# Will this change to a Trainium2 kernel pass its check?

The kernel runs 3 model parts in a row (bertl, mixerl, mpt1b) on the 8 cores of one Trainium2 chip. It is written with Tile and Bass and kept as a source tree under src/, which a build step joins into one file. The check builds it, runs it in the instruction-level simulator with the race detector on, and compares the outputs with a reference. The source before the change passes.

## The change

~~~diff
--- a/src/bertl/attention.py
+++ b/src/bertl/attention.py
@@ -71,8 +71,11 @@
             sums = [k.banks.single((128, 6, 65)) for _ in range(2)]
         yield from take(more, 1.0)
     yield from more
+    queries = qkv.project(k, "q", 1, 128, 512)
+    yield from take(queries, 1.4)
     yield softmax.tile_5(k, pT5, 0, 8)
     yield softmax.weigh_block(k, sums, blocks - 1, pT)
+    yield from queries
     yield softmax.tile_5(k, pT5, 8, 10)
     softmax.weigh_5(k, sums, pT5, 0, 8)
     softmax.divide(k, sums[0], mix[:, :, 0, :], 6)
@@ -82,28 +85,31 @@
     yield Done("mix0_sent")
     yield Done("mix0", 3.5, 1.8)
 def owners(k):
-    zeros, r = lambda: k.banks.pair()[:, 0, :], k.keep("rows0", oproj.Rows(k, 0))
+    r = oproj.Rows(k, 0)
+    yield qkv.augment(k, "q", 1, 128, 640)
+    for t in (1, 2, 3):
+        yield scores.one_tile(k, 1, scores.negated(k, 2), t)
+        k.warmer.emit(3)
     k["columns_b"].flip()
     yield Step(pe=0.1, v=0.3, slack=0.3)
-    yield from qkv.project(k, "q", 1, 128, 512)
-    yield qkv.augment(k, "q", 1, 128, 640)
-    for t in (1, 2):
-        yield scores.one_tile(k, 1, scores.negated(k, 2), t)
-        k.warmer.emit(3, zeros)
     yield Done("columns_b")
     yield Need("mix0")
     yield r.turn()
+    yield scores.one_tile(k, 1, scores.negated(k, 2), 4)
     for h in range(2):
-        yield scores.one_tile(k, 1, scores.negated(k, 2), 3 + h)
         yield from r.half(h)
     yield r.normalize()
     for h in range(2):
         yield scores.row(k, 2, (1, 5), h, "s", k.banks.misc)
-    yield Done("max_rest", 0.1)
     yield softmax.two_blocks(k, 0)
     yield softmax.two_blocks(k, 2)
     yield r.turn_back()
     yield from r.share(0)
+    for b in (4, 6, 8):
+        yield softmax.two_blocks(k, b)
+    yield from softmax.end(k)
+    for n in (1, 2):
+        yield from r.share(n)
 def take(steps, microseconds):
     for x in steps:
         yield x
--- a/src/bertl/config.py
+++ b/src/bertl/config.py
@@ -15,6 +15,6 @@
 SCALE = 0.125
 EPS = 1e-5
 HIDDEN_TILES = 4
-PARTS = ((0, 0, 3), (0, 3, 6), (1, 0, 4))
+PARTS = ((0, 0, 1), (0, 1, 3), (0, 3, 6), (1, 0, 4))
 WIDTHS = tuple((z - a) * OWN for _, a, z in PARTS)
 
--- a/src/bertl/ffn.py
+++ b/src/bertl/ffn.py
@@ -1,4 +1,4 @@
-from src.bertl.config import HIDDEN_TILES, K_STEPS, WIDTHS
+from src.bertl.config import HIDDEN_TILES, K_STEPS, PARTS, WIDTHS
 from src.common.exchange import to_owners
 from src.common.ffn import down_unit, up_unit
 from src.common.tokens import OWN
@@ -18,28 +18,28 @@
     return Done(f"b_{which}{n}", 2.6 if which == "first" else 6.0, 1.45 * (z - a))
 def lane_first(k):
     sends = {2: (0, 0, 3), 4: (1, 3, 5), 5: (2, 5, 6)}
-    for n in range(2):
+    for n, (_, a, z) in enumerate(PARTS[:-1]):
         yield Need(f"x1_{n}")
         k[f"x1_in{n}"].land()
         if n == 0:
             for b in ("hid", "part"):
                 k.keep(f"{b}_first", k.buf(f"{b}_first"))
         for h in range(HIDDEN_TILES):
-            yield from up_part(k, n, h, k["hid_first"], 3 * n)
-        for t in range(3 * n, 3 * n + 3):
+            yield from up_part(k, n, h, k["hid_first"], a)
+        for t in range(a, z):
             yield from down(k, "first", t, "vs")
             if t in sends:
                 yield send(k, "first", *sends[t])
     yield Done("first_done")
     put_off_down(k)
 def lane_rest(k):
-    yield Need("x1_2")
+    yield Need("x1_3")
     yield Need("b_first2")
-    k["x1_in2"].land()
+    k["x1_in3"].land()
     for b in ("hid", "part"):
         k.keep(f"{b}_rest", k.buf(f"{b}_rest"))
     for h in range(HIDDEN_TILES):
-        yield from up_part(k, 2, h, k["hid_rest"], 0, 4)
+        yield from up_part(k, 3, h, k["hid_rest"], 0, 4)
     for t in range(4):
         yield from down(k, "rest", t, "ss", 4)
     yield Need("m_crit_sent")
--- a/src/bertl/norm_m.py
+++ b/src/bertl/norm_m.py
@@ -11,7 +11,7 @@
     norm.affine(k, y0, v, mean, rstd, k["row_gm"][:rows, :], k["row_bm"][:rows, :], n2[:rows, :])
     return Step(v=4.2)
 def first(k):
-    yield Need("x1c1")
+    yield Need("x1c2")
     yield Need("first_done")
     total = OwnerSum(k, 96, 7)
     yield total.add_flipped(k["x1c"])
--- a/src/bertl/oproj.py
+++ b/src/bertl/oproj.py
@@ -45,9 +45,6 @@
     def share(self, n):
         _, a, z = PARTS[n]
         yield from share(self.k, n, self.normed[:, :, a * OWN : z * OWN], WIDTHS[n])
-def second_part(k):
-    yield Need("mix1_sent")
-    yield from k["rows0"].share(1)
 def rest(k):
     r = Rows(k, 1)
     yield Need("mix1")
@@ -56,7 +53,7 @@
         yield from r.half(h)
     yield r.normalize()
     yield r.turn_back()
-    yield from r.share(2)
+    yield from r.share(3)
 def share(k, n, normed, width):
     x1T, every = (k.keep(f"{b}{n}", k.buf(f"{b}{n}")) for b in ("x1T", "x1_all"))
     tmp = k.buf(f"x1_tmp{n}")
@@ -66,7 +63,7 @@
     k.keep(f"x1_in{n}", to_all(k, every.rearrange("p r j t -> p r (j t)"), x1T.rearrange("p j t -> p (j t)")))
     yield Done(f"x1_{n}_sent")
     yield Done(f"x1_{n}", 2.6, 1.2 + width * 0.075)
-    if n < 2:
+    if n < 3:
         x1c = k.keep("x1c", k.buf("x1c")) if n == 0 else k["x1c"]
         res = x1c[:, :, sum(WIDTHS[:n]) : sum(WIDTHS[: n + 1])]
     else:
--- a/src/bertl/plan.py
+++ b/src/bertl/plan.py
@@ -35,9 +35,9 @@
     "x_own": Buf((N + 1, 1024), "load", "ffn", slots=2),
     "n1": Buf((N, 1024), A, "ffn", slots=2),
     **{f"x1_tmp{n}": Buf((128, 8, w), A, "ffn", F32) for n, w in enumerate(WIDTHS)},
-    **{f"x1T{n}": Buf((128, 8, w), A, "p.up" if n == 2 else "norm") for n, w in enumerate(WIDTHS)},
+    **{f"x1T{n}": Buf((128, 8, w), A, "p.up" if n == 3 else "norm") for n, w in enumerate(WIDTHS)},
     "x1c": Buf((128, 8, OWNED[0]), A, "norm"),
-    **{f"x1_all{n}": Buf((128, 8, 8, w), "ffn" if n > 1 else A, "chan" if n == 2 else "ffn") for n, w in enumerate(WIDTHS)},
+    **{f"x1_all{n}": Buf((128, 8, 8, w), "ffn" if n > 2 else A, "chan" if n == 3 else "ffn") for n, w in enumerate(WIDTHS)},
     "w_up": Buf((128, 8, 512), "load", "chan"),
     "w_down": Buf((128, 4, 1024), "load", "chan"),
     "x1r": Buf((128, 8, OWNED[1]), A, "p.up"),
--- a/src/bertl/softmax.py
+++ b/src/bertl/softmax.py
@@ -1,7 +1,7 @@
 from concourse import mybir
 from src.bertl.config import HEAD, HEADS, SEG
 from src.bertl.mix import send
-from src.common.weave import Done, Hold, Need, Step
+from src.common.weave import Done, Step
 ALU, ACT = mybir.AluOpType, mybir.ActivationFunctionType
 HALF, KEYS = SEG // 2, 5
 BLOCKS = [(h, r) for h in range(HEADS) for r in range(KEYS)]
@@ -43,13 +43,9 @@
         k.nc.tensor.matmul(ps[:, c, :], lhsT=k["kA1"][:, h, r * 128 : (r + 1) * 128], rhs=k["qA1"][:, h, 128:], start=True, stop=True)
     k.nc.scalar.activation(out=pT[:, b : b + 2, :512], in_=ps, func=ACT.Exp)
     return Step(pe=0.54, s=1.07, slack=1.3)
-def rest(k):
-    yield Need("x1_0_sent")
+def end(k):
     pT, mix = k["pT_rest"], k.keep("mix1", k.buf("mix1"))
-    for b in range(4, len(BLOCKS), 2):
-        yield two_blocks(k, b)
     for h in range(HEADS):
-        yield Hold("misc", True)
         sums = k.banks.misc((128, 4, HEAD + 1))
         for t in range(4):
             for r in range(KEYS):
@@ -57,8 +53,8 @@
                 k.nc.tensor.matmul(sums[:, t, :], lhsT=lhs, rhs=k["vA1"][:, r, h, :], start=r == 0, stop=r == KEYS - 1)
         yield Step(pe=0.8)
         yield divide(k, sums, mix[:, :, h, :], 4)
-        yield Hold("misc", False)
+    k.warmer.emit(4)
     send(k, 1)
     yield Done("mix1_sent")
-    yield Done("mix1", 3.0, 1.2)
+    yield Done("mix1", 6.0, 1.2)
 
--- a/src/common/warm.py
+++ b/src/common/warm.py
@@ -1,6 +1,6 @@
 EVERY = 0.25
 MOST = 20
-SCORES, UNTIL = 20.0, 85.0
+SCORES, UNTIL = 66.0, 85.0
 class Warmer:
     def __init__(self, k):
         self.k, self.z = k, k.buf("zeros")
--- a/src/schedule.py
+++ b/src/schedule.py
@@ -1,5 +1,5 @@
 from concourse import mybir
-from src.bertl import attention, ffn as bffn, loads as bloads, norm_m, oproj, qkv, softmax
+from src.bertl import attention, ffn as bffn, loads as bloads, norm_m, oproj, qkv
 from src.common.outputs import Outgoing
 from src.common.warm import Warmer
 from src.common.weave import Alone, Done, Idle, Need, Weaver
@@ -16,7 +16,7 @@
     yield from pnorm.lane(k)
 def side_work(k):
     yield Need("columns_b")
-    yield Need("mix0_sent")
+    yield Need("mix1_sent")
     yield Idle("v")
     yield mloads.prepare(k)
     yield Idle("v")
@@ -58,7 +58,7 @@
         mloads.load_rest(k)
         Weaver(k.warmer).run([
             spine(k), tail(k), norm_m.rest(k), channel_ffn.finish(k, "rest"), outputs(k), mlp.finish(k),
-            Alone(attention.lane(k)), softmax.rest(k), oproj.second_part(k), oproj.rest(k), channel_ffn.lane(k, "crit"), channel_norm.residual(k),
+            Alone(attention.lane(k)), oproj.rest(k), channel_ffn.lane(k, "crit"), channel_norm.residual(k),
             side_work(k), pfold.lane(k), bffn.lane_first(k), bffn.lane_rest(k), channel_ffn.lane(k, "rest"), mlp.lane(k),
         ])
 
~~~

## Review

The first question is which files make up src/ and which of them hold the exchange, weave, bank and plan code that the change leans on.

~~~text
$ wc -l src/*
    1 src/NAME
  112 src/bertl/attention.py
   19 src/bertl/config.py
   47 src/bertl/ffn.py
   22 src/bertl/inputs.py
   28 src/bertl/loads.py
    5 src/bertl/mix.py
   34 src/bertl/norm_m.py
   75 src/bertl/oproj.py
   58 src/bertl/plan.py
   44 src/bertl/qkv.py
   69 src/bertl/scores.py
   63 src/bertl/softmax.py
  206 src/build.py
   56 src/common/arena.py
   13 src/common/banks.py
   17 src/common/columns.py
   27 src/common/consts.py
   31 src/common/exchange.py
   27 src/common/ffn.py
    8 src/common/flip.py
   12 src/common/mm.py
   28 src/common/norm.py
    5 src/common/order.py
   20 src/common/outputs.py
   30 src/common/pipeline.py
   32 src/common/program.py
   26 src/common/reduce.py
    4 src/common/routes.py
    5 src/common/rows.py
   43 src/common/stream.py
   13 src/common/tokens.py
   15 src/common/warm.py
   79 src/common/weave.py
   10 src/main.py
   45 src/mixerl/channel_ffn.py
   33 src/mixerl/channel_norm.py
    7 src/mixerl/config.py
   15 src/mixerl/fold.py
   24 src/mixerl/loads.py
   38 src/mixerl/plan.py
   30 src/mixerl/token_mix.py
   12 src/mixerl/token_norm.py
    8 src/mpt1b/config.py
   14 src/mpt1b/fold.py
   18 src/mpt1b/loads.py
   43 src/mpt1b/mlp.py
   17 src/mpt1b/norm.py
   14 src/mpt1b/plan.py
   16 src/plan.py
   63 src/schedule.py
 1681 total
~~~

The file list gives src/common/weave.py as 79 lines. This read asks how the Weaver orders Done, Need, Hold, Step, Alone and Idle, and how it fails when a name is needed but never done.

~~~text
$ cat -n src/common/weave.py | sed -n '1,79p'
1	from typing import NamedTuple
2	COLUMNS = 1900.0
3	TINY = 0.065
4	class Step(NamedTuple):
5	    pe: float = 0.0
6	    v: float = 0.0
7	    s: float = 0.0
8	    slack: float = 0.0
9	    lag: float = 0.0
10	class Need(NamedTuple):
11	    event: str
12	class Done(NamedTuple):
13	    event: str
14	    lag: float = 0.0
15	    net: float = 0.0
16	class Idle(NamedTuple):
17	    engine: str
18	class Hold(NamedTuple):
19	    kind: str
20	    on: bool
21	def mm(n, columns):
22	    return n * max(columns / COLUMNS, TINY)
23	class Alone(NamedTuple):
24	    work: object
25	class Lane:
26	    def __init__(self, work):
27	        self.alone = isinstance(work, Alone)
28	        self.work, self.ready, self.need, self.last = work.work if self.alone else work, 0.0, None, 0.0
29	class Weaver:
30	    def __init__(self, idle, begin=4.5, warm=17.0, slow=1.6):
31	        self.now, self.clock, self.events, self.net = begin, {"v": begin, "s": begin}, {}, 0.0
32	        self.warm, self.slow, self.idle, self.held = warm, slow, idle, set()
33	    def start(self, lane):
34	        if lane.need is None:
35	            return lane.ready
36	        if isinstance(lane.need, Hold):
37	            return None if lane.need.on and lane.need.kind in self.held else lane.ready
38	        if isinstance(lane.need, Idle):
39	            return max(lane.ready, self.clock[lane.need.engine])
40	        at = self.events.get(lane.need.event)
41	        return None if at is None else max(lane.ready, at)
42	    def step(self, lane):
43	        if isinstance(lane.need, Hold):
44	            (self.held.add if lane.need.on else self.held.discard)(lane.need.kind)
45	        lane.need = None
46	        try:
47	            op = next(lane.work)
48	        except StopIteration:
49	            return False
50	        if isinstance(op, (Need, Idle, Hold)):
51	            lane.need = op
52	        elif isinstance(op, Done):
53	            at = max(self.now, lane.last)
54	            if op.net:
55	                at = self.net = max(self.net, at) + op.net
56	            self.events[op.event] = at + op.lag
57	        else:
58	            self.now += op.pe * (self.slow if self.now < self.warm else 1.0)
59	            lane.last = self.now
60	            for e, cost in (("v", op.v), ("s", op.s)):
61	                if cost:
62	                    self.clock[e] = max(self.clock[e], self.now) + cost
63	                    lane.last = max(lane.last, self.clock[e])
64	            lane.ready = max(self.now, lane.last - op.slack) + op.lag
65	        return True
66	    def run(self, works):
67	        lanes = [Lane(w) for w in works]
68	        while lanes:
69	            starts = [(self.start(x), x) for x in lanes]
70	            lane = next((x for at, x in starts if at is not None and (x.alone or at <= self.now)), None)
71	            if lane and lane.alone:
72	                self.now = max(self.now, self.start(lane))
73	            if lane is None:
74	                known = [at for at, _ in starts if at is not None]
75	                assert known, f"lanes wait for {[x.need for x in lanes]}"
76	                self.idle.fill(self.now, min(known))
77	                self.now = min(known)
78	            elif not self.step(lane):
79	                lanes.remove(lane)
~~~

Weave.py line 75 asserts when no lane has a known start. The file list gives src/schedule.py as 63 lines. This read asks which lanes run together.

~~~text
$ cat -n src/schedule.py | sed -n '1,63p'
1	from concourse import mybir
2	from src.bertl import attention, ffn as bffn, loads as bloads, norm_m, oproj, qkv, softmax
3	from src.common.outputs import Outgoing
4	from src.common.warm import Warmer
5	from src.common.weave import Alone, Done, Idle, Need, Weaver
6	from src.mixerl import channel_ffn, channel_norm, fold, loads as mloads, token_mix, token_norm
7	from src.mpt1b import fold as pfold, loads as ploads, mlp, norm as pnorm
8	ENGINES = {mybir.EngineType.PE, mybir.EngineType.Activation, mybir.EngineType.DVE, mybir.EngineType.SP}
9	def spine(k):
10	    yield from norm_m.first(k)
11	    yield from token_norm.lane(k)
12	    yield from token_mix.lane(k)
13	    yield from channel_norm.lane(k)
14	def tail(k):
15	    yield from channel_ffn.finish(k, "crit")
16	    yield from pnorm.lane(k)
17	def side_work(k):
18	    yield Need("columns_b")
19	    yield Need("mix0_sent")
20	    yield Idle("v")
21	    yield mloads.prepare(k)
22	    yield Idle("v")
23	    yield fold.fold(k)
24	def outputs(k):
25	    y0, y1 = k.outs[0], k.outs[1]
26	    y0_first = (("hx_sent", 0, 1, 2), ("delta_sent", 1, 0, 2), ("m_crit_sent", 2, 512, 1))
27	    sent = []
28	    for event, n, row, step in y0_first:
29	        yield Need(event)
30	        sent.append(Outgoing(k, k.buf(f"y0_all_first{n}"), k["y0_first"][32 * n : 32 * n + 32, :], y0, ((2, row, step),)))
31	        yield Done("y0_out", 0, 2.9)
32	    yield Need("n3")
33	    for x in sent:
34	        x.store()
35	    yield Need("m_rest_sent")
36	    yield Need("y0_rest")
37	    rest = Outgoing(k, k.buf("y0_all_rest"), k["y0_rest"], y0, ((4, 768, 1),))
38	    crit = Outgoing(k, k.buf("y1_all_crit"), k["y1_crit"], y1, ((2, 1, 2),))
39	    yield Done("y0_rest_out", 0, 8.5)
40	    yield Need("y1_rest")
41	    last = Outgoing(k, k.buf("y1_all_rest"), k["y1_rest"][32:, :], y1, ((2, 0, 2), (2, 512, 1)))
42	    yield Done("y1_out", 3.0, 5.7)
43	    yield Need("p0")
44	    for x in (rest, crit):
45	        x.store()
46	    yield Need("y1_out")
47	    last.store()
48	def run(k):
49	    with k.tc.manual_schedule(engines=ENGINES):
50	        bloads.load_early(k)
51	        k.warmer = Warmer(k)
52	        qkv.make_room(k)
53	        k.warmer.emit(11)
54	        bloads.load_late(k)
55	        mloads.load_up(k)
56	        ploads.load_up(k)
57	        bloads.load_rows_late(k)
58	        mloads.load_rest(k)
59	        Weaver(k.warmer).run([
60	            spine(k), tail(k), norm_m.rest(k), channel_ffn.finish(k, "rest"), outputs(k), mlp.finish(k),
61	            Alone(attention.lane(k)), softmax.rest(k), oproj.second_part(k), oproj.rest(k), channel_ffn.lane(k, "crit"), channel_norm.residual(k),
62	            side_work(k), pfold.lane(k), bffn.lane_first(k), bffn.lane_rest(k), channel_ffn.lane(k, "rest"), mlp.lane(k),
63	        ])
~~~

The weave and schedule listings showed events matched by name. This search asks where each Need, Done and Hold stands in src/, and in particular who needs max_rest, x1_2, x1c1, x1_0_sent and x1_1_sent.

~~~text
$ grep -rnE '(Need|Done|Hold)\(' src
src/mpt1b/norm.py:7:    yield Need("y1_crit")
src/mpt1b/norm.py:16:    yield Done("n3_sent")
src/mpt1b/norm.py:17:    yield Done("n3", 2.3, 2.8)
src/mpt1b/mlp.py:10:    yield Need("n3")
src/mpt1b/mlp.py:12:    yield Need("w_pup")
src/mpt1b/mlp.py:30:        yield Done(f"p{c}", 2.6, 1.5)
src/mpt1b/mlp.py:34:        yield Need(f"p{c}")
src/mpt1b/fold.py:5:    yield Need("columns_b")
src/mpt1b/fold.py:6:    yield Need("x1_0")
src/mpt1b/fold.py:14:    yield Done("w_pup")
src/bertl/norm_m.py:14:    yield Need("x1c1")
src/bertl/norm_m.py:15:    yield Need("first_done")
src/bertl/norm_m.py:19:        yield Need(f"b_first{n}")
src/bertl/norm_m.py:25:    yield Need("b_rest0")
src/bertl/norm_m.py:31:    yield Need("n3_sent")
src/bertl/norm_m.py:34:    yield Done("y0_rest")
src/bertl/attention.py:82:    yield Done("mix0_sent")
src/bertl/attention.py:83:    yield Done("mix0", 3.5, 1.8)
src/bertl/attention.py:93:    yield Done("columns_b")
src/bertl/attention.py:94:    yield Need("mix0")
src/bertl/attention.py:102:    yield Done("max_rest", 0.1)
src/bertl/ffn.py:18:    return Done(f"b_{which}{n}", 2.6 if which == "first" else 6.0, 1.45 * (z - a))
src/bertl/ffn.py:22:        yield Need(f"x1_{n}")
src/bertl/ffn.py:33:    yield Done("first_done")
src/bertl/ffn.py:36:    yield Need("x1_2")
src/bertl/ffn.py:37:    yield Need("b_first2")
src/bertl/ffn.py:45:    yield Need("m_crit_sent")
src/bertl/ffn.py:47:    yield Done("b_rest_sent")
src/bertl/softmax.py:47:    yield Need("x1_0_sent")
src/bertl/softmax.py:52:        yield Hold("misc", True)
src/bertl/softmax.py:60:        yield Hold("misc", False)
src/bertl/softmax.py:62:    yield Done("mix1_sent")
src/bertl/softmax.py:63:    yield Done("mix1", 3.0, 1.2)
src/bertl/qkv.py:20:    yield Hold("misc", True)
src/bertl/qkv.py:31:    yield Hold("misc", False)
src/bertl/oproj.py:49:    yield Need("mix1_sent")
src/bertl/oproj.py:53:    yield Need("mix1")
src/bertl/oproj.py:67:    yield Done(f"x1_{n}_sent")
src/bertl/oproj.py:68:    yield Done(f"x1_{n}", 2.6, 1.2 + width * 0.075)
src/bertl/oproj.py:75:    yield Done(f"x1c{n}", 2.0)
(76 lines in all)
~~~

The listing of files gives src/bertl/oproj.py as 75 lines. This read asks how Rows, half, turn, turn_back and share use banks, tiles and the exchange.

~~~text
$ cat -n src/bertl/oproj.py | sed -n '1,75p'
1	from concourse import mybir
2	from src.bertl.config import EPS, K_STEPS, OWNED, PARTS, WIDTHS
3	from src.common import norm
4	from src.common.exchange import to_all
5	from src.common.flip import flip
6	from src.common.mm import chain_steps
7	from src.common.tokens import OWN
8	from src.common.weave import Done, Need, Step
9	ALU = mybir.AluOpType
10	def column(c, tokens):
11	    return c.unsqueeze(2).broadcast_to([128, K_STEPS, tokens])
12	def accumulators(k, g):
13	    if g == 0:
14	        return [k.banks.single()[: OWNED[g], :] for _ in range(2)]
15	    pair = k.banks.pair()
16	    return [pair[: OWNED[g], h, :] for h in range(2)]
17	class Rows:
18	    def __init__(self, k, g):
19	        self.k, self.g, self.rows = k, g, OWNED[g]
20	    def turn(self):
21	        k, g, rows = self.k, self.g, self.rows
22	        k[f"mix{g}_in"].land()
23	        self.mixT = k.buf(f"mixT{g}")
24	        ps = flip(k, k[f"mixR{g}"].rearrange("p r f -> p (r f)"), rows)
25	        k.nc.vector.tensor_tensor(out=self.mixT, in0=ps, in1=column(k["b_v"], rows), op=ALU.add)
26	        self.halves, self.stats = accumulators(k, g), norm.Stats(k, rows)
27	        return Step(pe=0.5, v=0.15 + rows * 0.0084)
28	    def half(self, h):
29	        k, g, cols = self.k, self.g, slice(h * 512, (h + 1) * 512)
30	        own = k[f"x_own{g}"][: self.rows + 1, cols]
31	        pairs = [(k.consts.eye_ones[g], own)] + [(self.mixT[:, j, :], k["w_o"][:, j, cols]) for j in range(K_STEPS)]
32	        yield from chain_steps(k, self.halves[h], pairs, 512, 3)
33	        self.stats.add(self.halves[h])
34	        yield Step(v=0.7, slack=0.7)
35	    def normalize(self):
36	        k, rows = self.k, self.rows
37	        mean, rstd = self.stats.finish(EPS)
38	        self.n1 = k.buf("n1", self.g)[:rows, :]
39	        for h, acc in enumerate(self.halves):
40	            norm.normalize(k, self.n1[:, h * 512 : (h + 1) * 512], acc, mean, rstd)
41	        return Step(v=2.7)
42	    def turn_back(self):
43	        self.normed = flip(self.k, self.n1, self.rows)
44	        return Step(pe=0.4)
45	    def share(self, n):
46	        _, a, z = PARTS[n]
47	        yield from share(self.k, n, self.normed[:, :, a * OWN : z * OWN], WIDTHS[n])
48	def second_part(k):
49	    yield Need("mix1_sent")
50	    yield from k["rows0"].share(1)
51	def rest(k):
52	    r = Rows(k, 1)
53	    yield Need("mix1")
54	    yield r.turn()
55	    for h in range(2):
56	        yield from r.half(h)
57	    yield r.normalize()
58	    yield r.turn_back()
59	    yield from r.share(2)
60	def share(k, n, normed, width):
61	    x1T, every = (k.keep(f"{b}{n}", k.buf(f"{b}{n}")) for b in ("x1T", "x1_all"))
62	    tmp = k.buf(f"x1_tmp{n}")
63	    k.nc.vector.tensor_tensor(out=tmp, in0=normed, in1=column(k["g_a"], width), op=ALU.mult)
64	    k.nc.vector.tensor_tensor(out=x1T, in0=tmp, in1=column(k["b_a"], width), op=ALU.add)
65	    yield Step(pe=0.2, v=1.0)
66	    k.keep(f"x1_in{n}", to_all(k, every.rearrange("p r j t -> p r (j t)"), x1T.rearrange("p j t -> p (j t)")))
67	    yield Done(f"x1_{n}_sent")
68	    yield Done(f"x1_{n}", 2.6, 1.2 + width * 0.075)
69	    if n < 2:
70	        x1c = k.keep("x1c", k.buf("x1c")) if n == 0 else k["x1c"]
71	        res = x1c[:, :, sum(WIDTHS[:n]) : sum(WIDTHS[: n + 1])]
72	    else:
73	        res = k.keep("x1r", k.buf("x1r"))
74	    k.nc.gpsimd.tensor_tensor(out=res, in0=x1T, in1=column(k["b_down"], width), op=ALU.add)
75	    yield Done(f"x1c{n}", 2.0)
~~~

Printed lines of oproj.py show line 43 keeping the flipped rows as a view that share reads later. This search asks which bank flip.py takes for that view.

~~~text
$ grep -rnE '.*' src/common/flip.py
1:from concourse import mybir
2:BF16 = mybir.dt.bfloat16
3:def flip(k, src, rows, blocks=8, strided=False, bank=None):
4:    ps = (bank or k.banks.misc)((128, blocks, rows), BF16)
5:    for j in range(blocks):
6:        cols = slice(j, blocks * 127 + j + 1, blocks) if strided else slice(j * 128, (j + 1) * 128)
7:        k.nc.tensor.transpose(ps[:, j, :], src[:rows, cols], k.consts.eye[:rows, :rows])
8:    return ps
~~~

The file list gives src/common/banks.py as 13 lines. This read asks how many PSUM banks each kind has.

~~~text
$ cat -n src/common/banks.py | sed -n '1,13p'
1	from concourse import mybir
2	BF16, F32 = mybir.dt.bfloat16, mybir.dt.float32
3	PAIRS, SINGLES, REST = 2, 2, 2
4	class Banks:
5	    def __init__(self, k):
6	        pool = lambda name, bufs: k.stack.enter_context(k.tc.psum_pool(name=name, bufs=bufs))
7	        self.pairs, self.singles, self.rest = pool("pairs", PAIRS), pool("singles", SINGLES), pool("rest", REST)
8	    def pair(self):
9	        return self.pairs.tile([128, 2, 512], F32, tag="pair", name="pair")
10	    def single(self, shape=(128, 512), dtype=F32):
11	        return self.singles.tile(list(shape), dtype, tag="single", name="single")
12	    def misc(self, shape=(128, 512), dtype=F32):
13	        return self.rest.tile(list(shape), dtype, tag="misc", name="misc")
~~~

Banks.py gives two misc slots and flip.py puts the normed view in one, so the misc rotation during the new end and share(1), share(2) is one hazard. The change also calls warmer.emit without the zeros bank and moves SCORES to 66. This read asks which bank the Warmer uses by default and where SCORES and UNTIL act.

~~~text
$ cat -n src/common/warm.py | sed -n '1,15p'
1	EVERY = 0.25
2	MOST = 20
3	SCORES, UNTIL = 20.0, 85.0
4	class Warmer:
5	    def __init__(self, k):
6	        self.k, self.z = k, k.buf("zeros")
7	        k.nc.vector.memset(self.z, 0.0)
8	    def emit(self, n, bank=None):
9	        if n:
10	            ps = bank() if bank else self.k.banks.single()
11	            for _ in range(n):
12	                self.k.nc.tensor.matmul(ps, lhsT=self.z[:, :128], rhs=self.z, start=True, stop=True)
13	    def fill(self, a, z):
14	        if SCORES < a and z < UNTIL:
15	            self.emit(min(int((z - a) / EVERY), MOST), self.k.banks.misc)
~~~

Softmax.py is changed in its tail, with the Holds dropped. This read asks which banks two_blocks, exponentials, weigh and divide take in the old source.

~~~text
$ cat -n src/bertl/softmax.py | sed -n '1,63p'
1	from concourse import mybir
2	from src.bertl.config import HEAD, HEADS, SEG
3	from src.bertl.mix import send
4	from src.common.weave import Done, Hold, Need, Step
5	ALU, ACT = mybir.AluOpType, mybir.ActivationFunctionType
6	HALF, KEYS = SEG // 2, 5
7	BLOCKS = [(h, r) for h in range(HEADS) for r in range(KEYS)]
8	def exponentials(k, b, pT):
9	    (h, r), ps = BLOCKS[b], k.banks.pair()
10	    for c in range(2):
11	        queries = k["qA0"][:, h, c * HALF : (c + 1) * HALF]
12	        k.nc.tensor.matmul(ps[:, c, :HALF], lhsT=k["kA0"][:, h, r * 128 : (r + 1) * 128], rhs=queries, start=True, stop=True)
13	    k.nc.scalar.activation(out=pT[:, b, :].rearrange("p (c t) -> p c t", c=2), in_=ps[:, :, :HALF], func=ACT.Exp)
14	    return Step(pe=0.35, s=0.7, slack=0.9)
15	def weigh_block(k, sums, b, pT):
16	    h, r = BLOCKS[b]
17	    for t in range(5):
18	        k.nc.tensor.matmul(sums[h][:, t, :], lhsT=pT[:, b, t * 128 : (t + 1) * 128], rhs=k["vA0"][:, r, h, :], start=r == 0 and t == 0, stop=False)
19	    return Step(pe=0.22)
20	def tile_5(k, pT5, a, z):
21	    ps = k.banks.pair()
22	    for b in range(a, z):
23	        h, r = BLOCKS[b]
24	        at = (b - a) % 4 * 128
25	        k.nc.tensor.matmul(ps[:, (b - a) // 4, at : at + 128], lhsT=k["kA1"][:, h, r * 128 : (r + 1) * 128], rhs=k["qA1"][:, h, :128], start=True, stop=True)
26	    src = ps.rearrange("p c (i t) -> p (c i) t", t=128)[:, : z - a, :]
27	    k.nc.scalar.activation(out=pT5[:, a:z, :], in_=src, func=ACT.Exp)
28	    cost = 0.2 + (z - a) * 0.107
29	    return Step(pe=0.07 * (z - a), s=cost, slack=cost)
30	def weigh_5(k, sums, pT5, a, z):
31	    for b in range(a, z):
32	        h, r = BLOCKS[b]
33	        k.nc.tensor.matmul(sums[h][:, 5, :], lhsT=pT5[:, b, :], rhs=k["vA1"][:, r, h, :], start=False, stop=r == KEYS - 1)
34	    return Step(pe=0.045 * (z - a))
35	def divide(k, sums, out, n):
36	    rsum = k.turn("rsum")[:, :n]
37	    k.nc.vector.reciprocal(out=rsum, in_=sums[:, :, HEAD])
38	    k.nc.vector.tensor_tensor(out=out, in0=sums[:, :, :HEAD], in1=rsum.unsqueeze(2).broadcast_to([128, n, HEAD]), op=ALU.mult)
39	    return Step(v=0.25 + 0.08 * n)
40	def two_blocks(k, b):
41	    pT, ps = k.keep("pT_rest", k.buf("pT")) if b == 0 else k["pT_rest"], k.banks.pair()
42	    for c, (h, r) in enumerate(BLOCKS[b : b + 2]):
43	        k.nc.tensor.matmul(ps[:, c, :], lhsT=k["kA1"][:, h, r * 128 : (r + 1) * 128], rhs=k["qA1"][:, h, 128:], start=True, stop=True)
44	    k.nc.scalar.activation(out=pT[:, b : b + 2, :512], in_=ps, func=ACT.Exp)
45	    return Step(pe=0.54, s=1.07, slack=1.3)
46	def rest(k):
47	    yield Need("x1_0_sent")
48	    pT, mix = k["pT_rest"], k.keep("mix1", k.buf("mix1"))
49	    for b in range(4, len(BLOCKS), 2):
50	        yield two_blocks(k, b)
51	    for h in range(HEADS):
52	        yield Hold("misc", True)
53	        sums = k.banks.misc((128, 4, HEAD + 1))
54	        for t in range(4):
55	            for r in range(KEYS):
56	                lhs = pT[:, h * KEYS + r, t * 128 : (t + 1) * 128]
57	                k.nc.tensor.matmul(sums[:, t, :], lhsT=lhs, rhs=k["vA1"][:, r, h, :], start=r == 0, stop=r == KEYS - 1)
58	        yield Step(pe=0.8)
59	        yield divide(k, sums, mix[:, :, h, :], 4)
60	        yield Hold("misc", False)
61	    send(k, 1)
62	    yield Done("mix1_sent")
63	    yield Done("mix1", 3.0, 1.2)
~~~

The change moves the one_tile calls that take the maxima of segment 1. This read asks which banks scores.py uses and which columns one_tile reads.

~~~text
$ cat -n src/bertl/scores.py | sed -n '1,69p'
1	from concourse import mybir
2	from src.bertl.config import HEAD, HEADS, SEG
3	from src.common.weave import Step
4	ALU, AXIS = mybir.AluOpType, mybir.AxisListType
5	HALF, EARLY = SEG // 2, 512
6	def negated(k, n):
7	    name = f"negm{n}"
8	    return k[name] if name in k.kept else k.keep(name, k.buf("negm", n))
9	def score(k, seg, h, t, keys, out):
10	    rows = slice(h * HEAD, (h + 1) * HEAD)
11	    k.nc.tensor.matmul(out, lhsT=k[f"qT{seg}"][rows, t * 128 : (t + 1) * 128], rhs=k[f"kT{seg}"][rows, keys], start=True, stop=True)
12	def minus_max(k, out, scores, axis=AXIS.X):
13	    k.nc.vector.tensor_reduce(out=out, in_=scores, axis=axis, op=ALU.max, negate=True)
14	def two_tiles(k, t):
15	    mx = k["neg_parts"]
16	    banks = [k.banks.pair() for _ in range(HEADS)]
17	    for i in range(2):
18	        for h, ps in enumerate(banks):
19	            score(k, 0, h, t + i, slice(0, EARLY), ps[:, i, :])
20	    for h, ps in enumerate(banks):
21	        minus_max(k, mx[:, t : t + 2, h, 0], ps)
22	    return Step(pe=0.55, v=2.3, slack=1.2)
23	def last_keys(k):
24	    mx = k["neg_parts"]
25	    banks = [k.banks.pair() for _ in range(HEADS)]
26	    for t in range(4):
27	        for h, ps in enumerate(banks):
28	            score(k, 0, h, t, slice(EARLY, SEG), ps[:, 0, t * 128 : (t + 1) * 128])
29	    for h, ps in enumerate(banks):
30	        minus_max(k, mx[:, :, h, 1], ps[:, 0, :].rearrange("p (t c) -> p t c", t=4))
31	    return Step(pe=0.35, v=1.2, slack=0.7)
32	def join_parts(k):
33	    mx = k["neg_parts"]
34	    k.nc.vector.tensor_tensor(out=negated(k, 0)[:, :4, :], in0=mx[:, :, :, 0], in1=mx[:, :, :, 1], op=ALU.min)
35	    return Step(v=0.1)
36	def tile_5(k, part):
37	    mx = k["mx5"] if part else k.keep("mx5", k.buf("mx5"))
38	    a, z = ((EARLY, SEG), (0, EARLY))[part]
39	    banks = [k.banks.misc() for _ in range(HEADS)]
40	    for h, ps in enumerate(banks):
41	        score(k, 1, h, 0, slice(a, z), ps[:, : z - a])
42	    for h, ps in enumerate(banks):
43	        minus_max(k, mx[:, h, part : part + 1], ps[:, : z - a])
44	    if part:
45	        k.nc.vector.tensor_tensor(out=negated(k, 1)[:, 0, :], in0=mx[:, :, 0], in1=mx[:, :, 1], op=ALU.min)
46	    return Step(pe=0.3 if part else 0.1, v=1.4 if part else 0.4, slack=1.4)
47	def row_5(k):
48	    negm, ps = negated(k, 1), k.banks.misc((128, HEADS, 128), mybir.dt.bfloat16)
49	    for h in range(HEADS):
50	        k.nc.tensor.transpose(ps[HEAD : HEAD + 1, h, :], negm[:, 0, h : h + 1], k.consts.eye)
51	    k.nc.vector.tensor_copy(out=k["qA1"][HEAD : HEAD + 1, :, :128], in_=ps[HEAD : HEAD + 1, :, :])
52	    return Step(pe=0.15, v=0.35)
53	def one_tile(k, seg, negm, t):
54	    banks = [k.banks.pair() for _ in range(HEADS)]
55	    for r in range(2):
56	        for h, ps in enumerate(banks):
57	            score(k, seg, h, t, slice(r * HALF, (r + 1) * HALF), ps[:, r, :HALF])
58	    for h, ps in enumerate(banks):
59	        minus_max(k, negm[:, t, h : h + 1], ps[:, :, :HALF], AXIS.XY)
60	    return Step(pe=0.45, v=1.5, slack=0.8)
61	def row(k, which, tiles, h, who, bank):
62	    (a, z), ps, negm, seg = tiles, bank((128, SEG), mybir.dt.bfloat16), negated(k, which), min(which, 1)
63	    n = (z - a) * 128
64	    for t in range(a, z):
65	        k.nc.tensor.transpose(ps[HEAD : HEAD + 1, (t - a) * 128 : (t - a + 1) * 128], negm[:, t, h : h + 1], k.consts.eye)
66	    src, dst = ps[HEAD : HEAD + 1, :n], k[f"qA{seg}"][HEAD : HEAD + 1, h, a * 128 : z * 128]
67	    cost = {who: 0.15 + n / 1000}
68	    k.nc.vector.tensor_copy(out=dst, in_=src) if who == "v" else k.nc.scalar.copy(out=dst, in_=src)
69	    return Step(pe=0.07 * (z - a), slack=0.6, **cost)
~~~

A fourth x1 exchange is added by the change to PARTS. This read asks how to_all and to_owners allocate semaphores, queues and receive counts.

~~~text
$ cat -n src/common/exchange.py | sed -n '1,31p'
1	from contextlib import ExitStack, contextmanager
2	from src.common.tokens import GROUP
3	RING = 64
4	AHEAD = 3
5	STREAMS = 16
6	@contextmanager
7	def _behind(k, earlier):
8	    with ExitStack() as stack:
9	        for x in earlier:
10	            stack.enter_context(k.tc.issue_after(x))
11	        yield
12	class Arrival:
13	    def __init__(self, cc, dst, src, arrived, inc, read, reads):
14	        self.cc, self.waits = cc, ((arrived, inc, dict(acquire=[dst])), (read, reads, dict(acquire_for_writing=[src])))
15	    def land(self):
16	        for sem, n, what in self.waits:
17	            self.cc.wait_inc(sem, n, **what)
18	def _send(k, dst, src, **word):
19	    stream = len(k.sends) % STREAMS
20	    if k.sends:
21	        k.tc.hold_ready_signals(GROUP, k.sends[-AHEAD:][0], stream=stream)
22	    with k.tc.collective(replica_groups=GROUP, shared_outs=[dst], sems=2 if k.sends else RING, stream=stream) as cc:
23	        arrived, read = cc.sems[:2]
24	        with _behind(k, k.sends[-1:] + [x.ins for x in (k.last_power,) if x]):
25	            inc = cc.remote_dma_broadcast_einops(dst, src, remote_sem=arrived, local_sem=read, **word)
26	        k.sends.append(cc.last_trigger.ins)
27	    return Arrival(cc, dst, src, arrived, inc, read, k.nc.gpsimd.remote_dma_broadcast_local_sem_inc)
28	def to_owners(k, dst, src, pattern, **sizes):
29	    return _send(k, dst, src, rearrange=pattern, sizes=sizes or None)
30	def to_all(k, dst, src, pattern="R p f -> S p R f", **sizes):
31	    return _send(k, dst, src, repeat=pattern, sizes=sizes or None)
~~~

The extra send in exchange.py is another hazard (streams modulo 16, ready signals held three back, semaphore ring 64); placement of resized x1 buffers is a third. This read asks whether up_part and lane_first index the hidden tile and the x1 parts rightly for widths 16, 32 and 48.

~~~text
$ cat -n src/bertl/ffn.py | sed -n '1,47p'
1	from src.bertl.config import HIDDEN_TILES, K_STEPS, WIDTHS
2	from src.common.exchange import to_owners
3	from src.common.ffn import down_unit, up_unit
4	from src.common.tokens import OWN
5	from src.common.weave import Done, Need
6	from src.mpt1b.loads import put_off_down
7	def up_part(k, n, h, hid, at, each=8):
8	    x, w = k[f"x1_all{n}"], WIDTHS[n] // OWN
9	    out = hid[:, h, at : at + w, :].rearrange("p i (r q) -> p r i q", q=OWN)
10	    rhs = lambda j: x[:, :, j, :]
11	    return up_unit(k, k["w_up"], h, w * 128, rhs, K_STEPS, out, "p (r i q) -> p r i q", dict(r=8, q=OWN), k["b_up"], each)
12	def down(k, which, t, who, each=8):
13	    hid, part = k[f"hid_{which}"], k[f"part_{which}"]
14	    return down_unit(k, k["w_down"], lambda j: hid[:, j, t, :], HIDDEN_TILES, 0, part[:, t, :], who, each)
15	def send(k, which, n, a, z):
16	    rcv = k.keep(f"rcv_{which}{n}", k.buf(f"rcv_{which}{n}"))
17	    k.keep(f"rs_{which}{n}", to_owners(k, rcv, k[f"part_{which}"][:, a:z, :], "R (S q) i c -> S (R q) i c", q=OWN))
18	    return Done(f"b_{which}{n}", 2.6 if which == "first" else 6.0, 1.45 * (z - a))
19	def lane_first(k):
20	    sends = {2: (0, 0, 3), 4: (1, 3, 5), 5: (2, 5, 6)}
21	    for n in range(2):
22	        yield Need(f"x1_{n}")
23	        k[f"x1_in{n}"].land()
24	        if n == 0:
25	            for b in ("hid", "part"):
26	                k.keep(f"{b}_first", k.buf(f"{b}_first"))
27	        for h in range(HIDDEN_TILES):
28	            yield from up_part(k, n, h, k["hid_first"], 3 * n)
29	        for t in range(3 * n, 3 * n + 3):
30	            yield from down(k, "first", t, "vs")
31	            if t in sends:
32	                yield send(k, "first", *sends[t])
33	    yield Done("first_done")
34	    put_off_down(k)
35	def lane_rest(k):
36	    yield Need("x1_2")
37	    yield Need("b_first2")
38	    k["x1_in2"].land()
39	    for b in ("hid", "part"):
40	        k.keep(f"{b}_rest", k.buf(f"{b}_rest"))
41	    for h in range(HIDDEN_TILES):
42	        yield from up_part(k, 2, h, k["hid_rest"], 0, 4)
43	    for t in range(4):
44	        yield from down(k, "rest", t, "ss", 4)
45	    yield Need("m_crit_sent")
46	    yield send(k, "rest", 0, 0, 4)
47	    yield Done("b_rest_sent")
~~~

Ffn.py indexes parts by n and takes at from the caller, which the change passes as a. The question now is whether any of the remaining open points, placement in the arena and Tile's semaphore handling, comes out as a failure.

## Verdict

1. The change projects q of segment 1 earlier, moves the last three two_blocks calls and softmax end into the Alone lane, where share(0) already stood, puts the shares 1 and 2 of rows0 there too, and splits x1 into four sends.
2. Names: no Need of max_rest or x1_0_sent remains after the change; x1c2 and x1_3 are produced by share(2) and share(3).
3. Misc banks: banks.py gives two. normed holds one through share(2), while end takes one at a time. weave.py line 70 lets the Alone lane run before the lanes listed after it, so the dropped Holds let no fill or later lane in. How Tile picks the slot while normed is live was not read; the old order likewise took two misc tiles before share(1), so this is weighed as likely safe.
4. Singles: both sums are divided before emit(3), and the accumulators are normalized before emit(4).
5. Maxima: tiles 1 to 4 of negm2 are written before row(2) reads them; augment follows the whole projection.
6. ffn.py: x1 parts start at a = 0, 1, 3 and cover six tiles; sends at tiles 2, 4 and 5 remain. Arrivals 0 to 3 are landed.
7. Exchange: one more send keeps the gate three back; reuse of ring semaphores by Tile was not read and stays open.
8. Arena: the x1 bytes keep their sum, but the placement was not computed; open, likely fits.
9. No line read makes a hazard fire; the misc slot weighs most and likely comes out safe.

Forecast: passes.

## The check

~~~text
tile_stack_bertl_mixerl_mpt1b.py: 49 modules, 1524 lines
Relative error of output 0 in the simulator: 4.077e-03
Relative error of output 1 in the simulator: 5.289e-03
Relative error of output 2 in the simulator: 6.015e-03
1 passed
~~~

## What the pass rests on

The check passed with errors of about 4e-3 to 6e-3, which leaves open how the two misc banks serve the held normed rows and the sums of end. This read asks what the changed end looks like.

~~~text
$ cat -n src/bertl/softmax.py | sed -n '40,60p'
40	def two_blocks(k, b):
41	    pT, ps = k.keep("pT_rest", k.buf("pT")) if b == 0 else k["pT_rest"], k.banks.pair()
42	    for c, (h, r) in enumerate(BLOCKS[b : b + 2]):
43	        k.nc.tensor.matmul(ps[:, c, :], lhsT=k["kA1"][:, h, r * 128 : (r + 1) * 128], rhs=k["qA1"][:, h, 128:], start=True, stop=True)
44	    k.nc.scalar.activation(out=pT[:, b : b + 2, :512], in_=ps, func=ACT.Exp)
45	    return Step(pe=0.54, s=1.07, slack=1.3)
46	def end(k):
47	    pT, mix = k["pT_rest"], k.keep("mix1", k.buf("mix1"))
48	    for h in range(HEADS):
49	        sums = k.banks.misc((128, 4, HEAD + 1))
50	        for t in range(4):
51	            for r in range(KEYS):
52	                lhs = pT[:, h * KEYS + r, t * 128 : (t + 1) * 128]
53	                k.nc.tensor.matmul(sums[:, t, :], lhsT=lhs, rhs=k["vA1"][:, r, h, :], start=r == 0, stop=r == KEYS - 1)
54	        yield Step(pe=0.8)
55	        yield divide(k, sums, mix[:, :, h, :], 4)
56	    k.warmer.emit(4)
57	    send(k, 1)
58	    yield Done("mix1_sent")
59	    yield Done("mix1", 6.0, 1.2)
~~~

Lines 46 to 59 show that each sum takes one misc bank, with all its matmuls before the next misc tile; the kernel's printed result is a pass. The question is whether a third misc tile in the midst of a sum stops the build.

While softmax.end runs, the flipped rows in normed (Rows.turn_back, misc) are still to be read by share(1) and share(2), and sums holds the second of the two misc banks. Between the taking of a sum's tile and its last matmul end has no yield, so no fill or other lane can write a misc tile inside a sum. The patch puts one warming tile in misc before each t. At t = 1 PE should wait for a bank: normed's needs DVE work behind divide, and sums' needs matmuls behind the warming one. Tile's scheduler should refuse this cycle.

~~~diff
--- a/src/bertl/softmax.py
+++ b/src/bertl/softmax.py
@@ -48,6 +48,7 @@
     for h in range(HEADS):
         sums = k.banks.misc((128, 4, HEAD + 1))
         for t in range(4):
+            k.warmer.emit(1, k.banks.misc)
             for r in range(KEYS):
                 lhs = pT[:, h * KEYS + r, t * 128 : (t + 1) * 128]
                 k.nc.tensor.matmul(sums[:, t, :], lhsT=lhs, rhs=k["vA1"][:, r, h, :], start=r == 0, stop=r == KEYS - 1)
~~~

Likely a deadlock at the build: Tile's scheduler should report core 0 stuck on tile slots or releases, naming a misc tile of the warming matmul in softmax.end; the simulator should not run.

~~~text
tile_stack_bertl_mixerl_mpt1b.py: 49 modules, 1525 lines
E   concourse.bass_interp.DeadlockException: Deadlock detected!
E   Tile w_pdown0_94_1424 (needed by I-2573, InstRemoteWaitInc from src/common/stream.py:19) is waiting for a slot of tag 'offset=49152 bytes=8192 bufs=1 align_bytes=32' of pool 'arena' (bufs=1); live tiles on the bytes of that tag's free slots: w_o_26_185.
E   Tile misc_991 (needed by I-992, InstMatmult from src/common/warm.py:12) is waiting for a slot of tag 'misc' (without tag= or offset=, a tile's tag is its name) of pool 'rest' (bufs=2); all of that tag's slots are held by misc_949, misc_983.
E   If the tiles on a line above must be live at the same time, raise bufs= for their tag or give some of them another tag.
E   If tiles on the same bytes must be live at the same time, give one of them other bytes, for example with offset= or a larger ring window.
Core 0 deadlocked waiting for tile slot w_pdown0_94_1424 (space=SB, bytes=1048576, tag=Some("offset=49152 bytes=8192 bufs=1 align_bytes=32_arena_95")) in I-2573
Core 0 deadlocked waiting for tile slot misc_991 (space=PSUM, bytes=262144, tag=Some("misc_rest_104")) in I-992
(cores stuck: [0]; every core's waits and its program are in check.log)
1 failed
~~~

## Why

The changed kernel passed. In src/bertl/softmax.py, end takes one misc tile per head and emits all of that head's matmuls before another misc tile, with no yield between. The flipped rows that share(1) and share(2) read later come from misc too, and src/common/banks.py gives misc two slots. The try put a warming tile in misc before each t: the build deadlocked with misc_991, for a matmul of src/common/warm.py:12, waiting while misc_949 and misc_983 held both slots. The message does not name their uses; normed and sums are likely. The runs do not isolate the dropped Holds, the Alone lane, the fourth x1 send or the arena placement. To carry away: with misc's two slots, each head's matmuls with no other misc tile among them passed, and warming tiles among them deadlocked the build.

Read before the verdict: src/common/weave.py:1-79, src/schedule.py:1-63, src/bertl/oproj.py:1-75, src/common/banks.py:1-13, src/common/warm.py:1-15, src/bertl/softmax.py:1-63, src/bertl/scores.py:1-69, src/common/exchange.py:1-31, src/bertl/ffn.py:1-47.
